# Will this change to a Trainium2 kernel pass its check?

The kernel runs 3 model parts in a row (wan, longf, mobilellm) on the 8 cores of one Trainium2 chip. It is written with Tile and Bass and kept as a source tree under src/, which a build step joins into one file. The check builds it, runs it in the instruction-level simulator with the race detector on, and compares the outputs with a reference. The source before the change passes.

## The change

~~~diff
--- a/src/longf/start.py
+++ b/src/longf/start.py
@@ -6,12 +6,12 @@
 from src.longf.config import FAR, REACH, TILE, WINDOW
 def fetches(ctx):
     names = ["b_q", "b_k", "b_v", "b_o", "b_down", "g_a", "b_a", "g_m", "b_m", "b_up"]
-    ctx.vecs["longf"] = Vectors(ctx, "l_", [(n, ctx.ins["longf_" + n]) for n in names], ctx.nc.sync)
+    ctx.vecs["longf"] = Vectors(ctx, "l_", [(n, ctx.ins["longf_" + n]) for n in names], ctx.nc.scalar)
     table = np.zeros((8, 128, 2), np.float32)
     table[0:2, :, 0] = FAR
     table[6:8, :, 1] = FAR
     src, edge = ctx.nc.inline_tensor(table, name="l_edges"), ctx.arena["l_edge"]
-    fetch(ctx, ctx.nc.sync, "l_edge", [(edge[:], src[bass.ds(ctx.rank, 1), :, :].rearrange("o p c -> (o p) c"))], [edge])
+    fetch(ctx, ctx.nc.scalar, "l_edge", [(edge[:], src[bass.ds(ctx.rank, 1), :, :].rearrange("o p c -> (o p) c"))], [edge])
 def mask(ctx):
     nc, m, edge = ctx.nc, ctx.arena["l_mask"], ctx.arena["l_edge"]
     nc.gpsimd.memset(m[:], 0.0)
--- a/src/mobilellm/start.py
+++ b/src/mobilellm/start.py
@@ -6,15 +6,15 @@
 from src.mobilellm.config import FAR, T
 def fetches(ctx):
     nc, a, ins = ctx.nc, ctx.arena, ctx.ins
-    ctx.vecs["mobilellm"] = Vectors(ctx, "m_", [(n, ins["mobilellm_" + n]) for n in ("g_a", "g_m")], nc.sync)
-    fetch(ctx, nc.sync, "m_cs", [(a["m_cs"][:, i, :], ins["mobilellm_" + n][:, :]) for i, n in enumerate(("cos", "sin"))], [a["m_cs"]])
+    ctx.vecs["mobilellm"] = Vectors(ctx, "m_", [(n, ins["mobilellm_" + n]) for n in ("g_a", "g_m")], nc.scalar)
+    fetch(ctx, nc.scalar, "m_cs", [(a["m_cs"][:, i, :], ins["mobilellm_" + n][:, :]) for i, n in enumerate(("cos", "sin"))], [a["m_cs"]])
     table = np.zeros((8, 128, 3), np.float32)
     for r in range(8):
         for j in range(3):
             if (r // 2) ^ (j + 1) > r // 2:
                 table[r, :, j] = FAR
     src, edge = nc.inline_tensor(table, name="m_edges"), a["m_edge"]
-    fetch(ctx, nc.sync, "m_edge", [(edge[:], src[bass.ds(ctx.rank, 1), :, :].rearrange("o p c -> (o p) c"))], [edge])
+    fetch(ctx, nc.scalar, "m_edge", [(edge[:], src[bass.ds(ctx.rank, 1), :, :].rearrange("o p c -> (o p) c"))], [edge])
 def mask(ctx):
     nc, m, edge = ctx.nc, ctx.arena["m_mask"], ctx.arena["m_edge"]
     nc.gpsimd.memset(m[:], 0.0)
--- a/src/wan/layer.py
+++ b/src/wan/layer.py
@@ -2,10 +2,10 @@
 from src.wan import attention, cross, ffn, ln1, mod, proj, reduce, source, start
 from src.wan.config import HEADS, T
 from src.wan.proj import TURN
-def begin(ctx):
+def begin(ctx, fetch_more):
     start.inputs(ctx)
     mod.activate(ctx)
-    ctx.stream.ahead(7)
+    ctx.stream.ahead(8)
     ctx.hello = ctx.net.hello(ctx.arena)
     start.vectors(ctx)
     ctx.consts.cast()
@@ -15,6 +15,9 @@
     norm, own = [ln1.normalize(ctx, t) for t in range(2)], mod.own_part(ctx, ["w_mod_a"])
     play((norm[0], 1), (norm[1], 1), (own, None))
     play((norm[0], None), (norm[1], None))
+    start.more_vectors(ctx)
+    start.source_vectors(ctx)
+    fetch_more()
     start.products(ctx)
     drain(mod.land(ctx, 0, ctx.nc.tensor))
     ln1.modulate(ctx)
@@ -24,7 +27,7 @@
     for t in range(2):
         ln1.residual(ctx, t, res[t])
         yield
-def keys(ctx, fetch_more):
+def keys(ctx):
     a, nc, vec = ctx.arena, ctx.nc, ctx.vecs["early"]
     sq, sums = a.next("sq"), []
     def done(j, xg):
@@ -35,11 +38,7 @@
                           lambda i: vec.col("b_k", i), sq, done)
     t = proj.post_key_sums(ctx, "kstat", sq, "kstat", "kstat_in")
     ctx.stream.hold(ctx.net, ctx.hello, t)
-    ctx.stream.ahead(2)
-    start.source_vectors(ctx)
-    ctx.stream.ahead(2)
-    start.more_vectors(ctx)
-    fetch_more()
+    ctx.stream.ahead(1)
     yield
     rk = a.next("rk")
     proj.key_scale(ctx, "kstat", t, "kstat", "kstat_in", rk)
@@ -84,14 +83,14 @@
     a, net, nc = ctx.arena, ctx.net, ctx.nc
     ctx.k_in, ctx.v_in, ctx.sums = [a.next("k_in") for _ in range(3)], [a.next("v_in") for _ in range(3)], {}
     res = [a.next("x0h") for _ in range(2)]
-    begin(ctx)
-    k, v, small = keys(ctx, fetch_more), values(ctx, clear_first), after_keys(ctx, res)
+    begin(ctx, fetch_more)
+    k, v, small = keys(ctx), values(ctx, clear_first), after_keys(ctx, res)
     play((k, 1), (small, 1), (k, HEADS + 1), (v, 1), (k, None), (small, 1), (v, None), (queries(ctx), None), (small, None))
     ctx.stream.hold(net, ctx.arrivals[-1])
-    drain(mod.own_part(ctx, ["w_mod_b.0", "w_mod_b.1"]), source_positions(ctx))
+    drain(source_positions(ctx))
     ctx.vecs["wan"].turn(TURN)
     proj.query_scale(ctx, "q", ctx.q_sums, a["qstat"], a["qstat_in"], a["rq"])
-    gate, keep = before_out(ctx), source_norm(ctx)
+    own, gate, keep = mod.own_part(ctx, ["w_mod_b.0", "w_mod_b.1"]), before_out(ctx), source_norm(ctx)
     for t in ctx.arrivals[:3]:
         net.land(t, nc.tensor)
     k_tiles = [a["k_own"], *ctx.k_in]
@@ -103,7 +102,7 @@
     play((look, 6))
     for t in ctx.arrivals[3:]:
         net.land(t, nc.tensor)
-    for beside in ([], [], [(gate, 1)], [(gate, 1)], [(gate, 1)], [], [], [], [(out[0], 1)], [(out[0], 1)], [(out[0], 1)], [(out[0], 1)], [(keep, 1), (out[0], 1)]):
+    for beside in ([(own, 1)], [(own, 2)], [(own, None)], [], [], [(gate, 1)], [(gate, 1)], [(gate, 1)], [(out[0], 1)], [(out[0], 1)], [(out[0], 1)], [(out[0], 1)], [(keep, 1), (out[0], 1)]):
         play((look, 1), *beside, (look, 1))
     play((keep, 1), (out[0], 1), (keep, None), (out[0], 1), (query[0], 1))
     net.retire(nc.tensor, "k_near", "k_far", "k_hop", "v_near", "v_far", "v_hop")
--- a/src/wan/plan.py
+++ b/src/wan/plan.py
@@ -61,12 +61,12 @@
     for w in ("w_k", "w_v", "w_q"):
         for c in range(2):
             tall12(w, c)
+    out.append(Load("w_mem", ((0, 128, (2, 1536)), None, ins["wan_mem"].rearrange("(t p) d -> p t d", p=128))))
+    out.append(Load("w_ckv", ((0, 128, (12, 192)), None, tall(ins["wan_w_ck"], slice(0, 192))),
+                    ((12 * 192, 128, (12, 192)), None, tall(ins["wan_w_cv"], slice(0, 192)))))
     for c in range(2):
         at = bass.ds(rank * 768 + 3072 + 384 * c, 384)
         out.append(Load(f"w_mod_b.{c}", ((0, 128, (12, 384)), None, tall(ins["wan_w_mod"], at))))
-    out.append(Load("w_mem", ((0, 128, (2, 1536)), None, ins["wan_mem"].rearrange("(t p) d -> p t d", p=128))))
-    out.append(Load("w_ckv", ((0, 128, (12, 192)), None, tall(ins["wan_w_ck"], slice(0, 192))),
-                    ((12 * 192, 128, (12, 192)), None, tall(ins["wan_w_cv"], slice(0, 192)))))
     for w in ("w_o", "w_cq", "w_co"):
         for c in range(2):
             if w == "w_cq":
--- a/src/wan/start.py
+++ b/src/wan/start.py
@@ -17,10 +17,10 @@
     a = ctx.arena
     fetch(ctx, ctx.nc.scalar, "cs", [(a["cs_rows"][:, i], ctx.ins[n].rearrange("(t p) e -> p t e", p=128)) for i, n in enumerate(("wan_cos", "wan_sin"))], [a["cs_rows"]])
 def source_vectors(ctx):
-    ctx.vecs["source"] = Vectors(ctx, "s_", [(n, ctx.ins["wan_" + n]) for n in ("b_ck", "g_ckn", "g_cqn")], ctx.nc.sync)
+    ctx.vecs["source"] = Vectors(ctx, "s_", [(n, ctx.ins["wan_" + n]) for n in ("b_ck", "g_ckn", "g_cqn")], ctx.nc.scalar)
 def more_vectors(ctx):
     names = ["b_cq", "b_v", "b_cv", "b_o", "b_co", "b_down", "b_up"]
-    ctx.vecs["wan"] = Vectors(ctx, "w_", [(n, ctx.ins["wan_" + n]) for n in names], ctx.nc.sync)
+    ctx.vecs["wan"] = Vectors(ctx, "w_", [(n, ctx.ins["wan_" + n]) for n in names], ctx.nc.scalar)
 def products(ctx):
     v = ctx.vecs["early"]
     v.turn(RING)
~~~

## Review

The change moves fetches to another queue, reorders weight loads and changes stream depth in wan. This look opens src/wan/layer.py to find out in which order begin and keys issue streams, vectors and the own parts.

~~~text
$ cat -n src/wan/layer.py | sed -n '1,80p'
1	from src.common.order import drain, play
2	from src.wan import attention, cross, ffn, ln1, mod, proj, reduce, source, start
3	from src.wan.config import HEADS, T
4	from src.wan.proj import TURN
5	def begin(ctx):
6	    start.inputs(ctx)
7	    mod.activate(ctx)
8	    ctx.stream.ahead(7)
9	    ctx.hello = ctx.net.hello(ctx.arena)
10	    start.vectors(ctx)
11	    ctx.consts.cast()
12	    mod.condition(ctx)
13	    for t in range(2):
14	        ln1.stats(ctx, t)
15	    norm, own = [ln1.normalize(ctx, t) for t in range(2)], mod.own_part(ctx, ["w_mod_a"])
16	    play((norm[0], 1), (norm[1], 1), (own, None))
17	    play((norm[0], None), (norm[1], None))
18	    start.products(ctx)
19	    drain(mod.land(ctx, 0, ctx.nc.tensor))
20	    ln1.modulate(ctx)
21	def after_keys(ctx, res):
22	    start.rotary(ctx)
23	    yield
24	    for t in range(2):
25	        ln1.residual(ctx, t, res[t])
26	        yield
27	def keys(ctx, fetch_more):
28	    a, nc, vec = ctx.arena, ctx.nc, ctx.vecs["early"]
29	    sq, sums = a.next("sq"), []
30	    def done(j, xg):
31	        t3 = a.next("t3")
32	        proj.rope(ctx, xg, lambda t1, t2: nc.vector.tensor_add(t3[:], t1[:], t2[:]))
33	        sums.append(t3)
34	    yield from proj.heads(ctx, "w_k", lambda k: a["hT"][:, :, k, :], lambda i: vec.col("g_kn", i), lambda i: a["bg"][:, 6 + i:7 + i],
35	                          lambda i: vec.col("b_k", i), sq, done)
36	    t = proj.post_key_sums(ctx, "kstat", sq, "kstat", "kstat_in")
37	    ctx.stream.hold(ctx.net, ctx.hello, t)
38	    ctx.stream.ahead(2)
39	    start.source_vectors(ctx)
40	    ctx.stream.ahead(2)
41	    start.more_vectors(ctx)
42	    fetch_more()
43	    yield
44	    rk = a.next("rk")
45	    proj.key_scale(ctx, "kstat", t, "kstat", "kstat_in", rk)
46	    wide = rk[:].unsqueeze(1).broadcast_to([128, 2, T])
47	    for j in range(3):
48	        nc.vector.tensor_mul(a["k_own"][:, 2 * j:2 * j + 2, :], sums[j][:], wide)
49	    ctx.k_sent = ctx.net.gather("k", *ctx.k_in, a["k_own"])
50	    yield
51	def values(ctx, clear_first):
52	    a = ctx.arena
53	    yield from proj.values(ctx, "w_v", lambda t, k: a["hT"][:, t, k, :], a["v_own"])
54	    ctx.v_sent = ctx.net.gather("v", *ctx.v_in, a["v_own"])
55	    clear_first(ctx)
56	    ctx.arrivals = [*ctx.net.forward(ctx.k_sent)]
57	    yield
58	def queries(ctx):
59	    a, nc, vec = ctx.arena, ctx.nc, ctx.vecs["early"]
60	    sq = a.next("sq")
61	    def done(j, xg):
62	        proj.rope(ctx, xg, lambda t1, t2: nc.vector.tensor_add(a["qT"][:, 2 * j:2 * j + 2, :], t1[:], t2[:]))
63	    yield from proj.heads(ctx, "w_q", lambda k: a["hT"][:, :, k, :], lambda i: vec.col("g_qn", i), lambda i: a["bg"][:, i:i + 1],
64	                          lambda i: vec.col("b_q", i), sq, done)
65	    ctx.q_sums = proj.row_sums(ctx, TURN, "q", sq, a["qstat"], a["qstat_in"], [slice(0, 128), slice(128, 256)])
66	    ctx.arrivals += ctx.net.forward(ctx.v_sent)
67	    yield
68	def source_positions(ctx):
69	    yield from start.memory(ctx)
70	    start.source_products(ctx)
71	    yield
72	    yield from source.project(ctx)
73	    ctx.source_sent = source.send(ctx)
74	    yield
75	def before_out(ctx):
76	    yield from mod.land(ctx, 24, ctx.nc.tensor)
77	    mod.biases(ctx)
78	    yield
79	def source_norm(ctx):
80	    yield from source.finish(ctx, ctx.source_sent)
~~~

Lines 5-43 showed begin calling ahead(7) and keys calling hold, ahead(2), source_vectors, ahead(2), more_vectors and fetch_more. This look asks what the rest of src/wan/layer.py does, in particular where own_part and the stream hold stand.

~~~text
$ cat -n src/wan/layer.py | sed -n '80,150p'
80	    yield from source.finish(ctx, ctx.source_sent)
81	    ctx.net.owe("source")
82	    yield
83	def run(ctx, clear_first, fetch_more, prepare, half_done):
84	    a, net, nc = ctx.arena, ctx.net, ctx.nc
85	    ctx.k_in, ctx.v_in, ctx.sums = [a.next("k_in") for _ in range(3)], [a.next("v_in") for _ in range(3)], {}
86	    res = [a.next("x0h") for _ in range(2)]
87	    begin(ctx)
88	    k, v, small = keys(ctx, fetch_more), values(ctx, clear_first), after_keys(ctx, res)
89	    play((k, 1), (small, 1), (k, HEADS + 1), (v, 1), (k, None), (small, 1), (v, None), (queries(ctx), None), (small, None))
90	    ctx.stream.hold(net, ctx.arrivals[-1])
91	    drain(mod.own_part(ctx, ["w_mod_b.0", "w_mod_b.1"]), source_positions(ctx))
92	    ctx.vecs["wan"].turn(TURN)
93	    proj.query_scale(ctx, "q", ctx.q_sums, a["qstat"], a["qstat_in"], a["rq"])
94	    gate, keep = before_out(ctx), source_norm(ctx)
95	    for t in ctx.arrivals[:3]:
96	        net.land(t, nc.tensor)
97	    k_tiles = [a["k_own"], *ctx.k_in]
98	    v_rows = [v[:, t, :] for v in (a["v_own"], *ctx.v_in) for t in range(2)]
99	    mix, xb, cq, stat, stat_in, rc = ([a.next(n) for _ in range(2)] for n in ("mixT", "x1", "cqT", "cstat", "cstat_in", "rc"))
100	    look = attention.attend(ctx, k_tiles, v_rows, mix)
101	    out = [reduce.attention_out(ctx, t, (0, 1), "w_o", mix[t], xb[t], "in_o", half_res=res[t], scale=2, bias_row=0) for t in range(2)]
102	    query = [cross.queries(ctx, t, xb[t], cq[t], stat[t], stat_in[t]) for t in range(2)]
103	    play((look, 6))
104	    for t in ctx.arrivals[3:]:
105	        net.land(t, nc.tensor)
106	    for beside in ([], [], [(gate, 1)], [(gate, 1)], [(gate, 1)], [], [], [], [(out[0], 1)], [(out[0], 1)], [(out[0], 1)], [(out[0], 1)], [(keep, 1), (out[0], 1)]):
107	        play((look, 1), *beside, (look, 1))
108	    play((keep, 1), (out[0], 1), (keep, None), (out[0], 1), (query[0], 1))
109	    net.retire(nc.tensor, "k_near", "k_far", "k_hop", "v_near", "v_far", "v_hop")
110	    mix2, xb2 = [a.next("mixT") for _ in range(2)], [a.next("x2") for _ in range(2)]
111	    seek = [cross.attend(ctx, t, cq[t], stat[t], stat_in[t], rc[t], mix2[t]) for t in range(2)]
112	    out2 = [reduce.attention_out(ctx, t, (0, 1), "w_co", mix2[t], xb2[t], "in_co", res=xb[t], bias_row=2) for t in range(2)]
113	    h2 = [a.next("h2T") for _ in range(2)]
114	    norm = [ffn.norm(ctx, xb2[t], h2[t]) for t in range(2)]
115	    play((query[0], 1), (out[1], 1), (query[0], 2), (out[1], 1), (query[0], 1), (out[1], 1), (seek[0], 1), (out[1], 1), (seek[0], 3),
116	         (out[1], 1), (seek[0], 1), (out[1], 1), (seek[0], 1), (out[1], 1), (query[1], 1), (seek[0], 1), (query[1], 2), (seek[0], None),
117	         (out2[0], 1), (query[1], 1), (out2[0], 1), (query[1], 1), (out2[0], 1), (seek[1], 1), (out2[0], 1),
118	         (seek[1], 3), (out2[0], 1), (seek[1], 1), (out2[0], 1), (seek[1], 1), (out2[0], 1), (norm[0], 1), (seek[1], 1), (norm[0], 1),
119	         (seek[1], None), (out2[1], 1), (norm[0], 2), (out2[1], 1), (norm[0], 1), (out2[1], 1), (norm[0], 1), (out2[1], 1),
120	         (norm[0], 1))
121	    up = [ffn.up(ctx, t, h2[t]) for t in range(2)]
122	    play((up[0], 1), (out2[1], 2), (up[0], 1), (out2[1], 1), (norm[1], 1), (up[0], 1), (norm[1], 3),
123	         (up[0], 1), (norm[1], None), (up[0], None), (up[1], 1), (ffn.halve(ctx, 0, xb2[0]), None), (prepare, 1),
124	         (up[1], 1), (ffn.halve(ctx, 1, xb2[1]), None), (prepare, None), (up[1], None))
125	    down = ffn.down(ctx, half_done)
126	    play((down, 6))
127	    return down
~~~

The first lines of src/wan/layer.py showed the order of calls in begin and keys, but not the code of the stream. This look asks which files define the stream, Vectors, fetch, hold and ahead in src/.

~~~text
$ grep -rnE 'def (ahead|hold|fetch|take|turn|own_part|land|hello|begin|more_vectors|post_key_sums)|class ' src
src/wan/proj.py:34:def post_key_sums(ctx, name, sq, stat, stat_in):
src/wan/cross.py:56:    def turn(u):
src/wan/layer.py:5:def begin(ctx):
src/wan/start.py:21:def more_vectors(ctx):
src/wan/mod.py:17:def own_part(ctx, slots):
src/wan/mod.py:35:def land(ctx, at, engine):
src/wan/attention.py:20:    def turn(u):
src/mobilellm/start.py:7:def fetches(ctx):
src/mobilellm/attention.py:19:    def turn(h):
src/common/arena.py:6:class Buf:
src/common/arena.py:48:class Arena:
src/common/arena.py:62:class Banks:
src/common/arena.py:65:    def take(self, ring, shape, dtype):
src/common/stream.py:7:class Load:
src/common/stream.py:15:class Stream:
src/common/stream.py:27:    def ahead(self, n=1):
src/common/stream.py:34:    def hold(self, net, *ts):
src/common/tables.py:3:class Tables:
src/common/consts.py:16:class Consts:
src/common/vectors.py:3:class Vectors:
src/common/vectors.py:19:    def turn(self, ring):
src/common/exchange.py:6:class Send:
src/common/exchange.py:21:class Line:
src/common/exchange.py:27:class Transfer:
src/common/exchange.py:36:class Net:
src/common/exchange.py:73:    def land(self, t, engine):
src/common/exchange.py:98:    def hello(self, arena):
src/common/fetch.py:1:def fetch(ctx, engine, name, pairs, tiles):
src/common/context.py:3:class Ctx:
src/longf/start.py:7:def fetches(ctx):
src/longf/attention.py:22:    def turn(u):
src/build.py:43:class Module:
src/build.py:112:            self.edit(n.lineno, line.index(n.name.encode(), line.index(b"class " if isinstance(n, ast.ClassDef) else b"def ", n.col_offset) + 4), n.name, self.prefix + n.name)
~~~

The grep put Load and Stream in src/common/stream.py with ahead at line 27 and hold at line 34, and the rest of layer.py showed own_part between hold (line 90) and turn (line 92). This look asks how slots, queues and holds are defined there.

~~~text
$ cat -n src/common/stream.py | sed -n '1,75p'
1	from src.common.arena import Buf
2	from src.common.types import BF16
3	SLOT = 4608
4	SLOTS, MORE = 10, 3
5	def ring_bufs(stages, more_from):
6	    return [Buf("ring", (128, SLOT), BF16, stages[0], stages[-1], copies=SLOTS), Buf("ring_more", (128, SLOT), BF16, more_from, stages[-1], copies=MORE)]
7	class Load:
8	    def __init__(self, name, *parts):
9	        self.name, self.parts = name, parts
10	    def issue(self, tc, slot, sem):
11	        with tc.tile_critical(done={(sem, 16 * len(self.parts)): [slot]}):
12	            for where, cols, src in self.parts:
13	                dst = view(slot, *where)
14	                tc.nc.sync.dma_start(out=dst if cols is None else dst[:, :, cols], in_=src).then_inc(sem, 16)
15	class Stream:
16	    def __init__(self, tc, arena, loads, grow_at):
17	        self.tc, self.arena, self.loads = tc, arena, list(loads)
18	        self.issued, self.slots = 0, {}
19	        self.sems = [tc.alloc_semaphore(f"ring{i}") for i in range(SLOTS + MORE)]
20	        self.order, turn = [], 0
21	        names = [load.name for load in self.loads]
22	        for n in range(len(names)):
23	            at = n - names.index(grow_at)
24	            joined = at >= 0 and at % (SLOTS + MORE) < MORE
25	            self.order.append(SLOTS + at % (SLOTS + MORE) if joined else turn % SLOTS)
26	            turn += not joined
27	    def ahead(self, n=1):
28	        for _ in range(min(n, len(self.loads) - self.issued)):
29	            load, place = self.loads[self.issued], self.order[self.issued]
30	            slot = self.arena.next("ring" if place < SLOTS else "ring_more")
31	            load.issue(self.tc, slot, self.sems[place])
32	            self.issued += 1
33	            self.slots[load.name] = slot
34	    def hold(self, net, *ts):
35	        here = net.local("held")
36	        with self.tc.tile_critical(done={(here, 1): []}):
37	            for t in ts:
38	                self.tc.nc.sync.wait_ge(t.line.recv, t.arrive)
39	            self.tc.nc.sync.nop().then_inc(here, 1)
40	    def get(self, name, off=0, parts=128, shape=None):
41	        while name not in self.slots:
42	            self.ahead()
43	        return view(self.slots[name], off, parts, shape)
44	def view(slot, off, parts, shape):
45	    n = 1
46	    for d in shape:
47	        n *= d
48	    assert off + n <= SLOT, (off, shape)
49	    flat = slot[0:parts, off:off + n]
50	    return flat if len(shape) == 1 else flat.rearrange("p (a b) -> p a b", a=shape[0])
51	def tall(src, cols):
52	    return src.rearrange("(k p) n -> p k n", p=128)[:, :, cols]
~~~

The grep put own_part at line 17 and land at line 35 of src/wan/mod.py. This look asks which PSUM ring, tiles and transfers own_part uses.

~~~text
$ cat -n src/wan/mod.py | sed -n '1,70p'
1	from src.common.matmul import accumulate
2	from src.common.tables import SILU
3	from src.common.types import ACT, ALU, BF16, F32
4	from src.common.exchange import RANKS, Send
5	from src.wan.config import KT
6	RING = (4, 5, 6, 7)
7	def condition(ctx):
8	    nc, a = ctx.nc, ctx.arena
9	    ps = ctx.banks.take(RING, (128, 12), BF16)
10	    nc.tensor.transpose(ps[:], a["cond_rows"][:], ctx.consts.ident[:12, :12])
11	    nc.vector.tensor_copy(a["condT"][:], ps[:])
12	    ctx.vecs["b_mod"].turn(RING)
13	def activate(ctx):
14	    rows = ctx.arena["cond_rows"]
15	    ctx.tables.use(SILU)
16	    ctx.nc.scalar.activation(rows[:], rows[:], ACT.Silu)
17	def own_part(ctx, slots):
18	    nc, a, n = ctx.nc, ctx.arena, 3 * len(slots)
19	    cond, ps, own, rows = a["condT"], ctx.banks.take((0,), (128, n), F32), a.next("mod_own"), a.next("mod_rows")
20	    for c, slot in enumerate(slots):
21	        w = ctx.stream.get(slot, shape=(12, 384))
22	        for j in range(3):
23	            accumulate(nc, ps[:, 3 * c + j:3 * c + j + 1],
24	                       [(w[:, k, 128 * j:128 * j + 128], cond[:, k:k + 1]) for k in range(KT)])
25	    yield
26	    nc.vector.tensor_copy(own[:, 0:n], ps[:])
27	    yield
28	    ps = ctx.banks.take((0,), (n, 128), F32)
29	    nc.tensor.transpose(ps[:], own[:, 0:n], ctx.consts.exact[:])
30	    yield
31	    nc.vector.tensor_copy(rows[0:n], ps[:])
32	    dst = a.next("mods_rows")
33	    ctx.mod_sent = n, dst, ctx.net.post(f"mod{n}", lambda r: [Send(q, dst[n * r:n * r + n, :], rows[0:n], own=2) for q in range(RANKS)], [dst], [rows])
34	    yield
35	def land(ctx, at, engine):
36	    nc, a, (n, rows, t) = ctx.nc, ctx.arena, ctx.mod_sent
37	    ctx.net.land(t, engine)
38	    ps = ctx.banks.take((0, 1), (128, RANKS * n), F32)
39	    nc.tensor.transpose(ps[:], rows[0:RANKS * n], ctx.consts.exact[:RANKS * n, :RANKS * n])
40	    yield
41	    nc.vector.tensor_add(a["mods"][:, at:at + RANKS * n], ps[:], ctx.vecs["b_mod"].col("b_mod", at, RANKS * n))
42	    i = 0 if at == 0 else 1
43	    nc.vector.tensor_scalar(a["mod_plus"][:, i, :], mod(ctx, 3 * i + 1, 0, KT), 1.0, None, op0=ALU.add)
44	    ctx.net.owe(f"mod{n}")
45	    yield
46	def biases(ctx):
47	    nc, a, vec = ctx.nc, ctx.arena, ctx.vecs["wan"]
48	    for i, (k, b) in enumerate(((2, "b_o"), (5, "b_down"))):
49	        nc.vector.scalar_tensor_tensor(a["mod_bias"][:, i, :], mod(ctx, k, 0, KT), 0.5, vec.col(b, 0, KT), op0=ALU.mult, op1=ALU.mult)
50	    nc.vector.tensor_scalar(a["mod_bias"][:, 2, :], vec.col("b_co", 0, KT), 0.5, None, op0=ALU.mult)
51	def mod(ctx, i, k=0, n=1):
52	    a = 12 * i + k
53	    return ctx.arena["mods"][:, a:a + n]
~~~

The diff moves the w_mod_b loads in src/wan/plan.py behind w_mem and w_ckv. This look asks for the load list of wan and its chunk sizes.

~~~text
$ cat -n src/wan/plan.py | sed -n '1,80p'
1	from concourse import bass
2	from src.common.arena import Buf
3	from src.common.stream import Load, tall
4	from src.common.types import BF16, F32
5	from src.wan.config import FF_OWN, KT, MEM, T, UP_TILES
6	STAGES = ["w_start", "w_mod", "w_kv", "w_q", "w_mem", "w_att", "w_cross", "w_ln2", "w_up", "w_down", "w_out"]
7	def bufs():
8	    s = "w_start"
9	    return [
10	        Buf("cond_rows", (12, 128), BF16, s, s), Buf("condT", (128, 12), BF16, s, "w_att"),
11	        Buf("b_vrows", (72, 128), BF16, s, s), Buf("b_vcols", (128, 72), F32, s, "w_att"),
12	        Buf("e_vrows", (24, 128), BF16, s, "w_mod"), Buf("e_vcols", (128, 24), F32, s, "w_q"),
13	        Buf("w_vrows", (96, 128), BF16, s, "w_mem"), Buf("w_vcols", (128, 96), F32, s, "w_down"),
14	        Buf("s_vrows", (8, 128), BF16, s, "w_att"), Buf("s_vcols", (128, 8), F32, s, "w_att"),
15	        Buf("bg", (128, 12), F32, s, "w_q"), Buf("gg", (128, 2), F32, s, "w_att"), Buf("bg_source", (128, 2), F32, s, "w_att"),
16	        Buf("mod_own", (128, 6), F32, s, "w_att", copies=2), Buf("mod_rows", (6, 128), F32, s, "w_att", copies=2),
17	        Buf("mods_rows", (48, 128), F32, s, "w_att", copies=2), Buf("mods", (128, 72), F32, s, "w_down"),
18	        Buf("mod_plus", (128, 2, KT), F32, s, "w_up"), Buf("mod_bias", (128, 3, KT), F32, s, "w_down"),
19	        *(Buf(f"x_rows{t}", (128, 1536), BF16, s, "w_q") for t in range(2)), Buf("hello", (1, 8), F32, s, "m_out", copies=2), Buf("n_rows", (128, 2, 1536), BF16, s, "w_mod"),
20	        Buf("bn", (128, 2, 3, 6), F32, s, s), Buf("mv", (128, 2, 2), F32, s, s),
21	        Buf("nT", (128, 2, KT, 128), BF16, s, "w_mod"),
22	        Buf("memT", (128, KT, MEM), BF16, "w_att", "w_att"),
23	        Buf("ck_part", (128, 2, MEM), BF16, "w_att", "w_cross"), Buf("cv_part", (128, 2, 192), BF16, "w_att", "w_cross"),
24	        Buf("ck_sq", (128, 2, MEM), BF16, "w_att", "w_att"), Buf("ck_sum", (1, MEM), F32, "w_att", "w_cross"), Buf("ck_sums", (8, MEM), F32, s, "w_cross"),
25	        Buf("x0h", (128, KT, 128), BF16, s, "w_cross", copies=2), Buf("x2h", (128, 2, KT, 128), BF16, "w_up", "l_in"),
26	        Buf("hT", (128, 2, KT, 128), BF16, "w_mod", "w_q"),
27	        Buf("cs_rows", (128, 2, 2, 64), BF16, s, "w_kv"), Buf("cs_twice", (128, 2, 2, 128), BF16, s, "w_kv"),
28	        Buf("cosT", (128, T), F32, s, "w_q"), Buf("sinT", (128, T), F32, s, "w_q"),
29	        Buf("xg", (128, 2, T), BF16, "w_kv", "w_q", copies=3), Buf("sq", (128, 6, T), BF16, "w_kv", "w_q"),
30	        Buf("t1", (128, 2, T), F32, "w_kv", "w_q", copies=2), Buf("t3", (128, 2, T), F32, "w_kv", "w_kv", copies=3),
31	        Buf("kstat", (128, T), F32, "w_kv", "w_q"), Buf("kstat_in", (128, T), F32, s, "w_kv"),
32	        Buf("rk", (128, T), F32, "w_kv", "w_cross", copies=2),
33	        Buf("qstat", (128, 2), F32, s, "w_down"), Buf("qstat_in", (128, 2), F32, s, "w_down"), Buf("rq", (128, 2), F32, s, "w_down"),
34	        Buf("ck", (128, 6, MEM), BF16, s, "w_ln2"), Buf("cv", (128, 2, 768), BF16, s, "w_ln2"),
35	        Buf("k_own", (128, 6, T), BF16, "w_kv", "w_att"), Buf("k_in", (128, 6, T), BF16, s, "w_att", copies=3),
36	        Buf("v_own", (128, 2, 768), BF16, "w_kv", "w_att"), Buf("v_in", (128, 2, 768), BF16, s, "w_att", copies=3),
37	        Buf("qT", (128, 6, T), BF16, "w_q", "w_att"),
38	        Buf("p", (128, 1024), BF16, "w_att", "w_ln2", copies=3),
39	        Buf("pT", (128, 8, 128), BF16, "w_att", "w_ln2", copies=2),
40	        Buf("st", (128, 8), F32, s, "w_down", copies=6),
41	        Buf("mixT", (128, 6, 128), BF16, "w_att", "w_up", copies=2),
42	        Buf("x1", (128, KT, 128), BF16, "w_att", "w_ln2", copies=2), Buf("x2", (128, KT, 128), BF16, "w_cross", "w_up", copies=2),
43	        Buf("part", (128, 4, 128), BF16, "w_att", "l_qkv", copies=6),
44	        Buf("in_o", (128, 4, 128), BF16, "w_q", "w_cross", copies=6),
45	        Buf("in_co", (128, 4, 128), BF16, "w_att", "w_up", copies=6),
46	        Buf("in_down", (128, 4, 128), BF16, "w_ln2", "l_qkv", copies=6),
47	        Buf("cqT", (128, 6, 128), BF16, "w_cross", "w_ln2", copies=2), Buf("csq", (128, 6, 128), BF16, "w_cross", "w_cross", copies=1),
48	        Buf("cstat", (128, 1), F32, s, "w_down", copies=2), Buf("cstat_in", (128, 1), F32, s, "w_down", copies=2),
49	        Buf("rc", (128, 1), F32, s, "w_down", copies=2),
50	        Buf("mean", (128, 128), F32, "w_ln2", "w_up", copies=2), Buf("rstd", (128, 128), F32, "w_ln2", "w_up", copies=2),
51	        Buf("sq2", (128, KT, 128), BF16, "w_ln2", "w_up"),
52	        Buf("h2T", (128, KT, 128), BF16, "w_ln2", "w_up", copies=2),
53	        Buf("hid", (128, UP_TILES, T), BF16, "w_up", "w_down"),
54	        Buf("x3T", (128, KT, T), BF16, "w_down", "l_qkv"), Buf("x3b", (128, 8, 6, 32), BF16, "w_down", "l_att"),
55	        Buf("y_rows", (128, 2, 1536), BF16, "w_out", "m_out"),
56	    ]
57	def loads(ins, rank):
58	    out = [Load("w_mod_a", ((0, 128, (12, 384)), None, tall(ins["wan_w_mod"], bass.ds(rank * 384, 384))))]
59	    def tall12(w, c, n=384):
60	        out.append(Load(f"{w}.{c}", ((0, 128, (12, n)), None, tall(ins["wan_" + w], slice(384 * c, 384 * c + n)))))
61	    for w in ("w_k", "w_v", "w_q"):
62	        for c in range(2):
63	            tall12(w, c)
64	    for c in range(2):
65	        at = bass.ds(rank * 768 + 3072 + 384 * c, 384)
66	        out.append(Load(f"w_mod_b.{c}", ((0, 128, (12, 384)), None, tall(ins["wan_w_mod"], at))))
67	    out.append(Load("w_mem", ((0, 128, (2, 1536)), None, ins["wan_mem"].rearrange("(t p) d -> p t d", p=128))))
68	    out.append(Load("w_ckv", ((0, 128, (12, 192)), None, tall(ins["wan_w_ck"], slice(0, 192))),
69	                    ((12 * 192, 128, (12, 192)), None, tall(ins["wan_w_cv"], slice(0, 192)))))
70	    for w in ("w_o", "w_cq", "w_co"):
71	        for c in range(2):
72	            if w == "w_cq":
73	                tall12(w, c)
74	            else:
75	                out.append(Load(f"{w}.{c}", ((0, 128, (6, 768)), None, tall(ins["wan_" + w], slice(768 * c, 768 * c + 768)))))
76	    for c in range(6):
77	        tall12("w_up", c, min(384, FF_OWN - 384 * c))
78	    down = ins["wan_w_down"]
79	    for c in range(6):
80	        cols = slice(256 * c, 256 * c + 256)
~~~

The printed lines show hazards: bank 0 of own_part (mod.py 19, 28) inside attention, ring slots after the reorder, late bytes under fetch_more, and engine order. Which stages bound the buffers that fetch_more fills, and which calls advance the stream?

~~~text
$ grep -rnE 'vrows"|_cs"|_edge"|\.ahead\(|\.hold\(|stream\.get|ring_bufs|Stream\(|fetch_more|STAGES|"l_mask"|"m_mask"' src
src/wan/proj.py:9:        w = ctx.stream.get(f"{weight}.{i // 3}", shape=(12, 384))
src/wan/proj.py:62:        w = ctx.stream.get(f"{weight}.{c}", shape=(12, 384))
src/wan/reduce.py:11:            w, at = ctx.stream.get(f"{weight}.{m // 6}", shape=(6, 768)), 128 * (m % 6)
src/wan/cross.py:17:            w = ctx.stream.get(f"w_cq.{i // 3}", shape=(12, 384))
src/wan/layer.py:8:    ctx.stream.ahead(7)
src/wan/layer.py:27:def keys(ctx, fetch_more):
src/wan/layer.py:37:    ctx.stream.hold(ctx.net, ctx.hello, t)
src/wan/layer.py:38:    ctx.stream.ahead(2)
src/wan/layer.py:40:    ctx.stream.ahead(2)
src/wan/layer.py:42:    fetch_more()
src/wan/layer.py:83:def run(ctx, clear_first, fetch_more, prepare, half_done):
src/wan/layer.py:88:    k, v, small = keys(ctx, fetch_more), values(ctx, clear_first), after_keys(ctx, res)
src/wan/layer.py:90:    ctx.stream.hold(net, ctx.arrivals[-1])
src/wan/start.py:44:    nc, rows, late = ctx.nc, ctx.stream.get("w_mem", shape=(2, 1536)), None
src/wan/source.py:11:    wk, wv = ctx.stream.get("w_ckv", shape=(12, COLS)), ctx.stream.get("w_ckv", 12 * COLS, shape=(12, COLS))
src/wan/plan.py:6:STAGES = ["w_start", "w_mod", "w_kv", "w_q", "w_mem", "w_att", "w_cross", "w_ln2", "w_up", "w_down", "w_out"]
src/wan/plan.py:11:        Buf("b_vrows", (72, 128), BF16, s, s), Buf("b_vcols", (128, 72), F32, s, "w_att"),
src/wan/plan.py:12:        Buf("e_vrows", (24, 128), BF16, s, "w_mod"), Buf("e_vcols", (128, 24), F32, s, "w_q"),
src/wan/plan.py:13:        Buf("w_vrows", (96, 128), BF16, s, "w_mem"), Buf("w_vcols", (128, 96), F32, s, "w_down"),
src/wan/plan.py:14:        Buf("s_vrows", (8, 128), BF16, s, "w_att"), Buf("s_vcols", (128, 8), F32, s, "w_att"),
src/wan/mod.py:21:        w = ctx.stream.get(slot, shape=(12, 384))
src/wan/ffn.py:41:        w = ctx.stream.get(f"w_up.{c}", shape=(12, n))
src/wan/ffn.py:57:        w, last = ctx.stream.get(slot, shape=(17, 256)), ctx.stream.get(slot, 17 * 256, 64, (256,))
src/mobilellm/start.py:10:    fetch(ctx, nc.sync, "m_cs", [(a["m_cs"][:, i, :], ins["mobilellm_" + n][:, :]) for i, n in enumerate(("cos", "sin"))], [a["m_cs"]])
src/mobilellm/start.py:16:    src, edge = nc.inline_tensor(table, name="m_edges"), a["m_edge"]
src/mobilellm/start.py:17:    fetch(ctx, nc.sync, "m_edge", [(edge[:], src[bass.ds(ctx.rank, 1), :, :].rearrange("o p c -> (o p) c"))], [edge])
src/mobilellm/start.py:19:    nc, m, edge = ctx.nc, ctx.arena["m_mask"], ctx.arena["m_edge"]
src/mobilellm/plan.py:5:STAGES = ["m_in", "m_qkv", "m_att", "m_o", "m_norm", "m_ff", "m_down", "m_out"]
src/mobilellm/plan.py:8:        Buf("m_vrows", (18, 128), BF16, start, "w_up"), Buf("m_vcols", (128, 18), F32, "w_up", "m_norm"),
src/mobilellm/plan.py:9:        Buf("m_edge", (128, 3), F32, start, "w_up"), Buf("m_mask", (128, KEYS), BF16, "w_up", "m_att"),
src/mobilellm/plan.py:10:        Buf("m_cs", (128, 2, 32), BF16, start, "m_qkv"),
src/mobilellm/sublayer.py:13:    w, last = ctx.stream.get("m_o", shape=(4, D)), ctx.stream.get("m_o_last", 0, 64, (D,))
src/mobilellm/sublayer.py:60:            w = ctx.stream.get(f"m_{n}.{c}", shape=(9, 512))
src/mobilellm/sublayer.py:73:        w = ctx.stream.get(f"m_down.{c}", shape=(12, WIDTH))
src/mobilellm/attention.py:9:    q, mask, mix = (a[n] for n in ("m_q", "m_mask", "m_mix"))
src/mobilellm/qkv.py:8:    cos, sin = (a["m_cs"][:, i, :].unsqueeze(1) for i in range(2))
src/mobilellm/qkv.py:27:    wb = ctx.stream.get("m_qkv", shape=(9, 448))
src/mobilellm/qkv.py:31:    wa = ctx.stream.get("m_q", shape=(9, 512))
src/schedule.py:7:from src.common.stream import Stream, ring_bufs
src/schedule.py:26:    stages = wan_plan.STAGES + longf_plan.STAGES + mobilellm_plan.STAGES
(58 lines in all)
~~~

m_vrows, m_edge and m_cs start at a name called start in src/mobilellm/plan.py lines 8-10, and ahead is printed in layer.py lines 8, 38 and 40 within 40 of 58 lines. This look asks in src/schedule.py where start, grow_at and fetch_more are set.

~~~text
$ cat -n src/schedule.py | sed -n '1,75p'
1	from src.common import consts
2	from src.common.arena import Arena, Banks
3	from src.common.context import Ctx
4	from src.common.exchange import Net
5	from src.common.order import chain
6	from src.common.rank0 import store
7	from src.common.stream import Stream, ring_bufs
8	from src.common.tables import Tables
9	from src.common.types import BF16
10	from src.longf import handover as longf_handover
11	from src.longf import layer as longf
12	from src.longf import output as longf_output
13	from src.longf import plan as longf_plan
14	from src.longf import qkv as longf_qkv
15	from src.longf import start as longf_start
16	from src.mobilellm import handover as mobilellm_handover
17	from src.mobilellm import layer as mobilellm
18	from src.mobilellm import plan as mobilellm_plan
19	from src.mobilellm import start as mobilellm_start
20	from src.wan import layer as wan
21	from src.wan import output as wan_output
22	from src.wan import plan as wan_plan
23	from src.wan import start as wan_start
24	def run(tc, ins, outs, sbuf, psum):
25	    nc = tc.nc
26	    stages = wan_plan.STAGES + longf_plan.STAGES + mobilellm_plan.STAGES
27	    arena = Arena(sbuf, [*ring_bufs(stages, "w_cross"), *consts.bufs(stages), *wan_plan.bufs(), *longf_plan.bufs(stages[0]), *mobilellm_plan.bufs(stages[0])], stages)
28	    ctx = Ctx(nc, tc, ins, outs, arena, Banks(psum))
29	    ctx.net, ctx.tables = Net(tc), Tables(nc)
30	    holds = [nc.dram_tensor(f"y{i}_hold", shape, BF16) for i, shape in enumerate(([1024, 1536], [640, 768]))]
31	    with tc.manual_schedule():
32	        wan_start.tokens(ctx)
33	        ctx.rank = nc.partition_id()
34	        ctx.stream = Stream(tc, arena, wan_plan.loads(ins, ctx.rank) + longf_plan.loads(ins) + mobilellm_plan.loads(ins), "w_up.4")
35	        ctx.consts = consts.Consts(ctx)
36	        handed = []
37	        rest = wan.run(ctx, lambda c: (longf_qkv.halo_buffers(c), mobilellm.clear_first(c)), lambda: (longf_start.fetches(ctx), mobilellm_start.fetches(ctx)),
38	                chain(longf.prepare(ctx), mobilellm.prepare(ctx)), lambda: handed.append(longf_handover.send(ctx)))
39	        mobilellm.clear_shares(ctx)
40	        longf.run(ctx, handed[0], chain(rest, wan_output.rows(ctx)), lambda: handed.append(mobilellm_handover.send_columns(ctx)))
41	        longf_output.rows(ctx)
42	        rows = mobilellm_handover.send_rows(ctx)
43	        h = mobilellm_handover.columns(ctx, handed[1])
44	        held = wan_output.send(ctx, holds[0]), longf_output.send(ctx, holds[1])
45	        def stores():
46	            ctx.stream.ahead(99)
47	            for i, t in enumerate(held):
48	                ctx.net.land(t, nc.sync)
49	                store(ctx, outs[i][:, :], holds[i][:, :])
50	        mobilellm.run(ctx, h, rows, stores)
51	        mobilellm.store_rows(ctx)
52	    ctx.net.retire(nc.sync, *list(ctx.net.open))
~~~

In src/schedule.py, start is stages[0] for the mobilellm and longf buffers, grow_at is w_up.4, and ctx.rank is nc.partition_id() at line 33. This look asks which banks attention.attend takes while own_part would hold bank 0.

~~~text
$ cat -n src/wan/attention.py | sed -n '1,70p'
1	from src.common.matmul import accumulate
2	from src.common.order import pipeline
3	from src.common.softmax import divide, exponents, transposes
4	from src.common.types import F32
5	from src.common.vectors import wide
6	from src.wan.config import HEADS, T
7	S, TR, AV = (4, 6), (3,), (2,)
8	def attend(ctx, keys, values, mix):
9	    nc, a, vec = ctx.nc, ctx.arena, ctx.vecs["wan"]
10	    q, rq, ps, p, flipped, pT, st, out = a["qT"], a["rq"], {}, {}, {}, {}, {}, {}
11	    def scores(u):
12	        t, i = divmod(u, HEADS)
13	        ps[u] = ctx.banks.take(S, (128, 1024), F32)
14	        for b, k in enumerate(keys):
15	            nc.tensor.matmul(ps[u][:, T * b:T * b + T], q[:, i, 128 * t:128 * t + 128], k[:, i, :], start=True, stop=True)
16	    def weights(u):
17	        t = u // HEADS
18	        p[u], st[u] = a.next("p"), a.next("st")
19	        exponents(ctx, ps[u][:], p[u][:], st[u], rq[:, t:t + 1])
20	    def turn(u):
21	        divide(ctx, p[u][:], st[u])
22	        flipped[u] = transposes(ctx, TR, p[u][:], [(128 * b, 128) for b in range(8)])
23	    def copy(u):
24	        pT[u] = a.next("pT")
25	        (nc.vector.tensor_copy if u % 3 == 2 else nc.scalar.copy)(pT[u][:], flipped[u])
26	    def sums(u):
27	        t, i = divmod(u, HEADS)
28	        g, j = divmod(i, 4)
29	        if j == 0:
30	            out[g] = ctx.banks.take(AV, (128, 4, 128), F32)
31	        accumulate(nc, out[g][:, j, :], [(v[:, 128 * i:128 * i + 128], pT[u][:, b, :]) for b, v in enumerate(values)])
32	    def keep(u):
33	        t, i = divmod(u, HEADS)
34	        if i in (3, 5):
35	            g, n = i // 4, i % 4 + 1
36	            nc.vector.tensor_add(mix[t][:, 4 * g:4 * g + n, :], out[g][:, 0:n, :], wide(vec.col("b_v", 4 * g, n), 128))
37	    yield from pipeline(2 * HEADS, (4, keep), (3, copy), (0, scores), (1, weights), (3, sums), None, (2, turn))
~~~

attend takes banks 2, 3 and 4-7 (line 7), so own_part's bank 0 is apart from it. The l_vrows, l_vcols and l_edge placement was cut off in the earlier grep. Which stages bound those buffers in src/longf/plan.py, and do they start at the first stage as the mobilellm ones do?

~~~text
$ cat -n src/longf/plan.py | sed -n '1,40p'
1	from src.common.arena import Buf
2	from src.common.stream import Load, tall
3	from src.common.types import BF16, F32
4	from src.longf.config import FF_TILES, HEADS, KT, T, TILE, WINDOW
5	STAGES = ["l_in", "l_qkv", "l_att", "l_o", "l_up", "l_down", "l_out"]
6	def bufs(start):
7	    return [
8	        Buf("l_vrows", (64, 128), BF16, start, "w_up"), Buf("l_vcols", (128, 64), F32, "w_up", "l_out"),
9	        Buf("l_edge", (128, 2), F32, start, "w_up"), Buf("l_mask", (TILE, 2, WINDOW), BF16, "w_up", "l_att"),
10	        Buf("l_in", (128, 5, KT, 32), BF16, "w_kv", "l_in"), Buf("l_x", (128, KT, T), BF16, "l_in", "l_o"),
11	        Buf("l_q", (128, HEADS, T), BF16, "w_up", "l_att"),
12	        Buf("l_k", (128, 3, T), BF16, "l_qkv", "l_att"), Buf("l_v", (TILE, 2, 384), BF16, "l_qkv", "l_att"),
13	        Buf("l_k_in", (128, 3, T), BF16, start, "l_att", copies=2), Buf("l_v_in", (TILE, 2, 384), BF16, start, "l_att", copies=2),
14	        Buf("l_p", (TILE, WINDOW), BF16, "l_att", "l_att", copies=3), Buf("l_pT", (TILE, 5, TILE), BF16, "l_att", "l_att", copies=3),
15	        Buf("l_st", (TILE, 4), F32, start, "l_out", copies=6),
16	        Buf("l_mix", (128, 3, TILE), BF16, "l_att", "l_o", copies=2),
17	        Buf("l_part", (128, KT, TILE), BF16, "l_att", "l_down", copies=2),
18	        Buf("l_in_o", (128, KT, TILE), BF16, "w_down", "l_o", copies=2), Buf("l_in_d", (128, KT, TILE), BF16, "l_att", "l_down", copies=2),
19	        Buf("l_z", (128, KT, TILE), F32, "l_in", "l_out", copies=4), Buf("l_zb", (128, KT, TILE), BF16, "l_att", "l_out", copies=2),
20	        Buf("l_mean", (128, TILE), F32, "l_att", "l_out", copies=2), Buf("l_rstd", (128, TILE), F32, "l_att", "l_out", copies=2),
21	        Buf("l_x1", (128, KT, TILE), BF16, "l_att", "l_down", copies=2),
22	        Buf("l_pre", (128, KT, TILE), F32, "l_att", "l_down", copies=2), Buf("l_hid", (128, FF_TILES, TILE), BF16, "l_att", "l_down", copies=2),
23	        Buf("l_y", (128, KT, T), BF16, "l_down", "l_out"), Buf("l_rows", (TILE, 2, 768), BF16, "l_out", "m_out"),
24	    ]
25	def loads(ins):
26	    w = {n: ins["longf_w_" + n] for n in ("q", "k", "v", "o", "up", "down")}
27	    full = slice(0, 384)
28	    out = [
29	        Load("l_qk", ((0, 128, (6, 384)), None, tall(w["q"], full)), ((2304, 128, (6, 384)), None, tall(w["k"], full))),
30	        Load("l_vo", ((0, 128, (6, 384)), None, tall(w["v"], full)), ((2304, 128, (3, 768)), None, tall(w["o"], slice(0, 768)))),
31	    ]
32	    for c in range(2):
33	        out.append(Load(f"l_up.{c}", ((0, 128, (6, 768)), None, tall(w["up"], slice(768 * c, 768 * c + 768)))))
34	    for c in range(2):
35	        out.append(Load(f"l_down.{c}", ((0, 128, (12, 384)), None, tall(w["down"], slice(384 * c, 384 * c + 384)))))
36	    return out
~~~

The l_ rows and edge start at the first stage (longf/plan.py 8-9), so those bytes have no earlier tenant. In src/common/order.py, does play run each generator exactly the stated number of steps, so that own_part's fourth step lands before gate starts?

~~~text
$ cat -n src/common/order.py | sed -n '1,45p'
1	def drain(*stages):
2	    for s in stages:
3	        for _ in s:
4	            pass
5	def chain(*stages):
6	    for s in stages:
7	        yield from s
8	def play(*steps):
9	    for stage, n in steps:
10	        if n is None:
11	            drain(stage)
12	        for _ in range(n or 0):
13	            next(stage, None)
14	def pipeline(n, *steps):
15	    for i in range(n + max(step[0] for step in steps if step)):
16	        for step in steps:
17	            if step is None:
18	                yield
19	            elif 0 <= i - step[0] < n:
20	                step[1](i - step[0])
21	        yield
~~~

play runs exactly the stated steps (order.py 8-13), so own_part ends before gate. The scalar register for l_edge and m_edge stays open, likely harmless. The bank and ring hazards have lines on both sides. Does the changed kernel pass the check?

## Verdict

1. The change moves the vector, cosine and edge fetches to the scalar queue inside begin, loads w_mem and w_ckv ahead of w_mod_b, and plays own_part beside attention instead of before it.
2. Bytes: w_, s_, l_ and m_ rows, edges and m_cs start at the first stage (plan.py 13-14, longf/plan.py 8-9, mobilellm/plan.py 8-10). condT, mod_own, mod_rows and mods_rows last to w_att.
3. Banks: own_part uses bank 0 (mod.py 19, 28); attention uses 2, 3 and 4-7 (attention.py 7). Gate and out on (0, 1) follow own_part.
4. Ring: w_mod_b takes places 9 and 0 instead of 7 and 8, from the order in stream.py 20-26; their next tenants are w_up loads, read after own_part.
5. Order: play runs 1, 2 and the remaining steps of own_part by the third entry; gate starts at the sixth. mod_sent is read then (mod.py 36). Sync's hold waits for v transfers posted earlier, which need no w_mod_b.
6. Open: the rank register on the scalar engine. No line settles it; partition_id without engines (schedule.py 33) likely covers all engines. This weighs most, and likely holds.

Forecast: passes.

## The check

~~~text
tile_stack_wan_longf_mobilellm.py: 49 modules, 1992 lines
Relative error of output 0 in the simulator: 4.532e-03
Relative error of output 1 in the simulator: 6.809e-03
Relative error of output 2 in the simulator: 7.194e-03
1 passed
~~~

## What the pass rests on

The run passed, so the scalar register question did not stop it. mod.py line 19 puts own_part's sums in bank 0, apart from banks 2, 3 and 4-7 of attention.py line 7. What happens if w_mod_b's sums take bank 2 while attention's sums are live there?

Bank 0 in mod.py line 19 keeps the sums of own_part apart from attention's bank 2 (AV, attention.py 7), now that own_part runs inside attend. After seven look steps sums(0) has written out[0] in bank 2, while sums(1) to sums(3) and keep(3) use that tile later. With bank 2, for w_mod_b alone, the first matmul of own_part waits for the last use of out[0], keep(3) on the vector engine (attention.py 36), which needs the matmuls of sums(1) to sums(3), and these stand behind it on the tensor engine. The scheduler should find this cycle at the build.

~~~diff
--- a/src/wan/mod.py
+++ b/src/wan/mod.py
@@ -16,7 +16,7 @@
     ctx.nc.scalar.activation(rows[:], rows[:], ACT.Silu)
 def own_part(ctx, slots):
     nc, a, n = ctx.nc, ctx.arena, 3 * len(slots)
-    cond, ps, own, rows = a["condT"], ctx.banks.take((0,), (128, n), F32), a.next("mod_own"), a.next("mod_rows")
+    cond, ps, own, rows = a["condT"], ctx.banks.take((0 if n == 3 else 2,), (128, n), F32), a.next("mod_own"), a.next("mod_rows")
     for c, slot in enumerate(slots):
         w = ctx.stream.get(slot, shape=(12, 384))
         for j in range(3):
~~~

Likely a deadlock at the build: Tile's scheduler should report that own_part's tile in bank 2 waits for the slot of attention's out tile, whose later matmuls stand behind it in the tensor engine's manual order. The 8 cores should never run.

~~~text
tile_stack_wan_longf_mobilellm.py: 49 modules, 1992 lines
E   concourse.bass_interp.DeadlockException: Deadlock detected!
E   Tile ps60_8305 (needed by I-8313, InstMatmult from src/common/matmul.py:4) is waiting for a slot of tag 'offset=4096 bytes=2048 bufs=1 align_bytes=32' of pool 'banks' (bufs=1); all of that tag's slots are held by ps59_8296.
E   If the tiles on a line above must be live at the same time, raise bufs= for their tag or give some of them another tag.
E   If tiles on the same bytes must be live at the same time, give one of them other bytes, for example with offset= or a larger ring window.
Core 0 deadlocked waiting for tile slot ps60_8305 (space=PSUM, bytes=262144, tag=Some("offset=4096 bytes=2048 bufs=1 align_bytes=32_banks_98")) in I-8313
(cores stuck: [0]; every core's waits and its program are in check.log)
1 failed
~~~

## Why

In the changed src/wan/layer.py, own_part for w_mod_b runs between steps of attend. Its PSUM tiles lie in bank 0 (src/wan/mod.py lines 19, 28), while src/wan/attention.py line 7 names bank 2, bank 3 and the ring (4, 6). With its first tile moved to bank 2, Tile's scheduler stopped the build: ps60 waited for the slot at offset 4096, held by ps59. The later uses of out[0], sums(1) to sums(3) and keep(3), are written after own_part's first matmul. This bears out the bank choice; the runs do not isolate the scalar queue, the load order or the rank value.

In these runs, the kernel passed with own_part's w_mod_b sums in bank 0, whether drained before attend or played between its steps, and the build failed with them in bank 2 between those steps.

Read before the verdict: src/wan/layer.py:1-80, src/wan/layer.py:80-150, src/common/stream.py:1-75, src/wan/mod.py:1-70, src/wan/plan.py:1-80, src/schedule.py:1-75, src/wan/attention.py:1-70, src/longf/plan.py:1-40, src/common/order.py:1-45.
